# Will this change to a Trainium2 kernel pass its check?

The kernel runs 4 model parts in a row (eva02, gmlpl, whispd, pythia410) on the 8 cores of one Trainium2 chip. It is written with Tile and Bass and kept as a source tree under src/, which a build step joins into one file. The check builds it, runs it in the instruction-level simulator with the race detector on, and compares the outputs with a reference. The source before the change passes.

## The change

~~~diff
--- a/src/common/constants.py
+++ b/src/common/constants.py
@@ -10,11 +10,18 @@
         self.power = zone.take("power", [128, 1], F32)
         self.ones = zone.take("ones_row", [1, 128], BF16)
         self.prime = zone.take("prime", [1, 1], F32)
+        self.many = zone.take("ones_rows", [32, 128], BF16)
+        self.even = zone.take("even", [32, 16], BF16)
+        self.odd = zone.take("odd", [1, 16], BF16)
         nc.gpsimd.memset(self.ident32[:], 1.0)
         nc.gpsimd.affine_select(out=self.ident32[:], in_=self.ident32[:], pattern=[[-1, 128]], compare_op=Alu.is_equal, fill=0.0, base=0, channel_multiplier=1)
         nc.vector.tensor_copy(self.ident[:], self.ident32[:])
         nc.vector.memset(self.ones[:], 1.0)
         nc.vector.memset(self.power[:], -0.5)
+        nc.vector.memset(self.many[:], 1.0)
+        for tile, first in ((self.even, 0), (self.odd, 1)):
+            nc.vector.memset(tile[:], 0.0)
+            nc.vector.memset(tile[:, first::2], 1.0)
         self.picks, self.own = {}, {}
         for a, width, at in ((16, 80, 32), (12, 12, 0), (6, 6, 0)):
             wide = zone.take(f"pick{a}", [8 * a, width], BF16)
--- a/src/common/own.py
+++ b/src/common/own.py
@@ -15,10 +15,10 @@
         for h in range(2):
             mm = env.nc.tensor.matmul(ps[h], lhsT=lhs, rhs=rhs[:, ps.cols(h)], start=i == 0, stop=False)
     return s.pe(mm)
-def add_rows(env, s, k, ps, land, n, a):
+def add_rows(env, s, k, ps, land, n, a, picks=None):
     for b in range(n):
         for h in range(2):
-            mm = env.nc.tensor.matmul(ps[h], lhsT=pick(k, n, b, a), rhs=land[:, b, ps.cols(h)], start=False, stop=b == n - 1)
+            mm = env.nc.tensor.matmul(ps[h], lhsT=picks[:, b, :] if picks else pick(k, n, b, a), rhs=land[:, b, ps.cols(h)], start=False, stop=b == n - 1)
     return [s.pe(mm)] * 2
 def sum_rows(env, s, k, ps, land, n, a, seeds):
     seed_rows(env, s, ps, seeds)
--- a/src/eva02/ffn.py
+++ b/src/eva02/ffn.py
@@ -33,16 +33,21 @@
         t = s.act(nc.scalar.activation(out=p.silu[i % 2][:], in_=self.env.arena.pair(self.pair_of[i], c.FF)[:, 0, :], func=Act.Silu))
         s.keep(t, p.silu[i % 2])
         return t
-    def multiply(self, i, silu):
+    def product(self, i, silu):
         nc, p, w, s = self.env.nc, self.p, self.w, self.s
         ps = self.env.arena.pair(self.pair_of[i], c.FF)
         wait(nc.vector, silu)
         hid = s.dve(nc.vector.tensor_tensor(out=w.hid[:, i, :], in0=ps[:, 1, :], in1=p.silu[i % 2][:], op=Alu.mult))
-        wait(nc.vector, hid)
-        st = s.dve(nc.vector.bn_stats(out=w.hst[:, i, :], in_=w.hid[:, i, :]))
         s.keep(hid, self.env.arena.pairs[self.pair_of[i]], p.silu[i % 2])
+        return hid
+    def statistics(self, i, hid):
+        w, s = self.w, self.s
+        wait(self.env.nc.vector, hid)
+        st = s.dve(self.env.nc.vector.bn_stats(out=w.hst[:, i, :], in_=w.hid[:, i, :]))
         s.keep(st, w.hid, w.hst)
         return st
+    def multiply(self, i, silu):
+        return self.statistics(i, self.product(i, silu))
     def activate(self, i):
         return self.multiply(i, self.silu(i))
 class LastSlot:
@@ -68,25 +73,26 @@
         t = s.dve(env.nc.vector.tensor_scalar(out=w.hid[:, i, :], in0=w.hid[:, i, :], scalar1=w.mv[:, i, 0:1], scalar2=w.mv[:, i, 1:2], op0=Alu.subtract, op1=Alu.mult))
     s.keep(t, w.mv, w.hid)
     return t
-def norm_hidden(env, s, p, k, w, mv_ready, banks, free=None):
-    nc, a = env.nc, env.arena
-    t = normalize(env, s, w, mv_ready)
-    wait(nc.tensor, t, free)
-    ready = []
+def turn_hidden(env, s, p, k, w, i, bank, ready, on_act):
+    nc, cols = env.nc, slice(i * 128, (i + 1) * 128)
+    ps = env.arena.bank16(bank, c.FFK * 128, c.FFW).rearrange("p (j n) -> p j n", j=c.FFK)
+    wait(nc.tensor, ready, s.used.get(bank))
     for j in range(c.FFK):
-        ps = a.bank16(banks[j], w.n * 128, c.FFW)
-        for i in range(w.n):
-            tr = nc.tensor.transpose(ps[:, i * 128:(i + 1) * 128], w.hid[:, i, j * c.FFW:(j + 1) * c.FFW], k.ident[:])
-        t = s.pe(tr)
-        if j == 1:
+        tr = nc.tensor.transpose(ps[:, j, :], w.hid[:, i, j * c.FFW:(j + 1) * c.FFW], k.ident[:])
+    t = s.pe(tr)
+    s.keep(t, w.hid, k.ident)
+    out = []
+    for j in range(c.FFK):
+        gain = p.cols2("g_hid", j)
+        if on_act:
             wait(nc.scalar, t)
-            ready.append(s.act(nc.scalar.activation(out=w.hidt[:, j, :], in_=ps, func=Act.Identity, scale=p.cols2("g_hid", j), bias=p.cols2("b_hid", j))))
+            out.append(s.act(nc.scalar.activation(out=w.hidt[:, j, cols], in_=ps[:, j, :], func=Act.Identity, scale=gain)))
         else:
             wait(nc.vector, t)
-            ready.append(s.dve(nc.vector.tensor_scalar(out=w.hidt[:, j, :], in0=ps, scalar1=p.cols2("g_hid", j), scalar2=p.cols2("b_hid", j), op0=Alu.mult, op1=Alu.add)))
-    s.keep(s.now("pe"), w.hid, k.ident)
-    s.keep(ready, w.hidt, *a.homes(banks))
-    return ready
+            out.append(s.dve(nc.vector.tensor_scalar(out=w.hidt[:, j, cols], in0=ps[:, j, :], scalar1=gain, scalar2=None, op0=Alu.mult)))
+    s.used[bank] = out
+    s.keep(out, w.hidt, p.cols2.cols, *env.arena.homes([bank]))
+    return out
 def down_slot(env, s, p, w, i, pair, ready, free=None):
     nc, a = env.nc, env.arena
     ps = a.pair(pair)
--- a/src/eva02/own.py
+++ b/src/eva02/own.py
@@ -1,12 +1,13 @@
 from concourse.mybir import AluOpType as Alu
 from src.common.arena import BF16
-from src.common.norm import row_apply_parts, row_stats
-from src.common.own import Halves, add_rows, seed_rows
+from src.common.norm import power, row_apply_parts, row_stats
+from src.common.own import Halves, add_rows, pick, seed_rows
 from src.common.section import wait
 from src.eva02 import config as c
 def high(x):
     return x[:].bitcast(BF16)[:, 1::2]
-def seed_attention(env, s, p, k, w, pair):
+def seed_attention(env, s, p, k, w, pair, free=None):
+    wait(env.nc.tensor, free)
     t = seed_rows(env, s, Halves(env.arena, pair, w.own, 512), [(k.ones[:, :w.own], p.brow[0]), (k.ident[:w.own, :w.own], w.xo)])
     s.keep(t, w.xo, p.brow[0], k.ident, k.ones)
 def sum_attention(env, s, k, w, pair):
@@ -32,17 +33,56 @@
 def low(env, s, w):
     t = s.pool(env.nc.gpsimd.tensor_tensor(out=w.xo[:], in0=w.x1[:], in1=high(w.x1), op=Alu.subtract))
     s.keep(t, w.x1, w.xo)
+def scale(env, s, p, k, w, bank):
+    nc, n = env.nc, w.own
+    mean, r, shift = (w.mv[:, i:i + 1] for i in range(3))
+    t = power(env, s, r, c.EPS, k.power[:n], s.dve(nc.vector.bn_aggr(out=w.mv[:, 0:2], in_=w.st_own[:])))
+    s.keep(t, w.st_own, k.power)
+    wait(nc.vector, t)
+    s.dve(nc.vector.tensor_scalar(out=w.diag[:, 0, :], in0=k.ident[:n, :n], scalar1=r, scalar2=None, op0=Alu.mult))
+    wait(nc.vector, s.dve(nc.vector.tensor_scalar(out=shift, in0=mean, scalar1=r, scalar2=-1.0, op0=Alu.mult, op1=Alu.mult)))
+    t = s.dve(nc.vector.tensor_scalar(out=w.diag[:, 1, :], in0=k.ident[:n, :n], scalar1=shift, scalar2=None, op0=Alu.mult))
+    s.keep(t, w.mv)
+    rows, lin = env.arena.bank(bank, n), env.arena.bank(bank, 64 + n, 16)[:, 64:]
+    wait(nc.tensor, t, s.used.get(bank))
+    nc.tensor.matmul(rows, lhsT=k.many[:n, :], rhs=w.diag[:, 0, :], start=True, stop=True)
+    nc.tensor.matmul(lin, lhsT=k.even[:n, :], rhs=w.diag[:, 1, :], start=True, stop=False)
+    t = s.pe(nc.tensor.matmul(lin, lhsT=k.odd[:], rhs=k.ones[:, :n], start=False, stop=True))
+    s.keep(t, w.diag, k.many, k.even, k.odd, k.ones)
+    wait(nc.vector, t)
+    for b in range(w.n):
+        s.dve(nc.vector.tensor_tensor(out=w.pick[:, b, :], in0=pick(k, w.n, b), in1=rows, op=Alu.mult))
+    t = s.used[bank] = s.dve(nc.vector.tensor_copy(w.lin[:], lin))
+    s.keep(t, w.pick, w.lin, k.picks[16][0], *env.arena.homes([bank]))
+def gain_and_bias(env, s, p, k, banks, free):
+    nc, a = env.nc, env.arena
+    wait(nc.vector, free)
+    for i, name in enumerate(("g_hid", "b_hid")):
+        u = s.dve(nc.vector.tensor_copy(p.gbcol[:, :, i], p.cols2.block(name, c.FFK)[:c.FFW, :]))
+    s.keep(u, p.cols2.cols)
+    wait(nc.tensor, u, free, *[s.used.get(bank) for bank in banks])
+    for h, bank in enumerate(banks):
+        for j in range(c.FFK):
+            mm = nc.tensor.matmul(a.bank(bank, 512, 2), lhsT=p.gbcol[:, j, :], rhs=p.wdown[:, j, h * 512:(h + 1) * 512], start=j == 0, stop=j == c.FFK - 1)
+        t = s.pe(mm)
+        wait(nc.scalar, t)
+        u = s.used[bank] = s.act(nc.scalar.copy(p.gbrow[:, h * 512:(h + 1) * 512], a.bank(bank, 512, 2)))
+        s.keep(u, *a.homes([bank]))
+    s.keep(t, p.gbcol, p.wdown)
+    s.keep(u, p.gbrow)
 def seed_ffn(env, s, p, k, w, pair, whole):
     eye = k.ident[:32, :32]
-    seeds = [(k.ones[:, :32], p.brow[1])] + [(eye, high(w.x1)), (eye, w.xo)] * whole
+    seeds = [(k.ones[:, :32], p.brow[1])]
+    if whole:
+        seeds += [(eye, high(w.x1)), (eye, w.xo), (w.lin[:], p.gb)]
     t = seed_rows(env, s, Halves(env.arena, pair, 32, 512), seeds)
     s.keep(t, p.brow[1], k.ones, env.arena.pairs[pair])
     if whole:
-        s.keep(t, w.x1, w.xo, k.ident)
+        s.keep(t, w.x1, w.xo, w.lin, p.gb, k.ident)
 def sum_ffn(env, s, k, w, pair):
-    ps = Halves(env.arena, pair, 32, 512)
-    ticks = add_rows(env, s, k, ps, w.land, 2, 16)
-    s.keep(ticks[-1], w.land, k.picks[16][0])
+    ps, picks = Halves(env.arena, pair, 32, 512), getattr(w, "pick", None)
+    ticks = add_rows(env, s, k, ps, w.land, 2, 16, picks)
+    s.keep(ticks[-1], w.land, picks or k.picks[16][0])
     return ps, ticks
 def add_residual(env, s, w, ps, ticks, rows=slice(0, 32)):
     for h in range(2):
--- a/src/eva02/plan.py
+++ b/src/eva02/plan.py
@@ -43,6 +43,9 @@
         self.wo = t("e_wo", [128, c.D])
         env.eva_part_end = {}
         self.w = {w: Wave(env, a["wave_" + w], k, w) for w in c.WAVES}
+        self.gbcol = t("e_gbcol", [c.FFW, c.FFK, 2])
+        self.gbrow = a["wave_a"].take("e_gbrow", [2, c.D])
+        self.gb = a["wave_a"].take("e_gb", [16, c.D])
         self.cols = Columns(env, a["main"], "e", 6, [(n, s("eva02_" + n), 128) for n in ("b_q", "b_k", "b_v")])
 class Wave:
     def __init__(self, env, zone, k, w):
@@ -63,9 +66,16 @@
         self.ln = NormBuffers(zone, f"e_ln2_{w}", own, c.D, k.power)
         self.hid = t(f"e_hid_{w}", [128, n, c.FF])
         self.hst = t(f"e_hst_{w}", [128, n, STATS], F32)
-        self.st_rows = t(f"e_str_{w}", [n * STATS, 128], F32)
-        self.st_all = landing(zone, f"e_sta_{w}", n)
-        self.mv = t(f"e_mv_{w}", [128, n, 2], F32)
+        if w == "a":
+            self.st_own = t("e_st_own", [own, 8, STATS], F32)
+            self.mv = t("e_mv_a", [own, 3], F32)
+            self.diag = t("e_diag", [own, 2, own])
+            self.pick = t("e_pick", [128, n, own])
+            self.lin = t("e_lin", [16, own])
+        else:
+            self.st_rows = t(f"e_str_{w}", [n * STATS, 128], F32)
+            self.st_all = landing(zone, f"e_sta_{w}", n)
+            self.mv = t(f"e_mv_{w}", [128, n, 2], F32)
         self.hidt = t(f"e_hidt_{w}", [c.FFW, c.FFK, n * 128])
         self.out = env.arena["link"].take(f"e_out_{w}", [own, c.D])
 
--- a/src/eva02/steps.py
+++ b/src/eva02/steps.py
@@ -76,17 +76,12 @@
 def low(env, p, wave):
     with Section(env, f"eva_low_{wave}") as s:
         own.low(env, s, p.w[wave])
-def gate_slots(env, s, k, p, w, slots, pair_of=(0, 1, 0), extra=None, beside=None):
+def gate_slots(env, s, k, p, w, slots, pair_of=(0, 1, 0)):
     pairs = env.arena.pairs
     prime(env, s, k, Act.Silu)
     g = ffn.Gate(env, s, p, k, w, {i: pair_of[i] for i in slots})
-    ready = None
     if 0 in slots:
-        def ahead():
-            g.biases()
-            if extra:
-                extra()
-        ready = turn_slots(env, s, k, w.rows, w.ht, (4, 5, 6), p.cols2, "g_m", "b_m", (1, 3, 5), g.block, extra=ahead)
+        ready = turn_slots(env, s, k, w.rows, w.ht, (4, 5, 6), p.cols2, "g_m", "b_m", (1, 3, 5), g.block, extra=g.biases)
         s.keep(ready[-3:], pairs[2], pairs[3])
         s.keep(ready, p.cols2.cols)
     else:
@@ -94,46 +89,41 @@
         for kt in range(c.KT):
             g.block(kt)
     for i in slots:
-        st = g.activate(i)
-    if beside:
-        beside()
-    if w.n - 1 in slots:
-        t = shared_stats.turn_out(env, s, k, w.hst, w.st_rows, 6, st, ready)
-        s.keep(t, pairs[3])
+        g.activate(i)
 def gate(env, k, p, wave, slots, pair_of):
     with Section(env, f"eva_gate_{wave}") as s:
         gate_slots(env, s, k, p, p.w[wave], slots, pair_of)
-def gate_and_seeds(env, k, p, pair):
-    with Section(env, "eva_gate_b") as s:
-        gate_slots(env, s, k, p, p.w["b"], [0], extra=lambda: own.seed_ffn(env, s, p, k, p.w["a"], pair, True))
 def gate_last(env, last):
     with Section(env, "eva_gate_last") as s:
         last.start(s)
         env.rank_on(env.nc.vector)
-def gate_and_sums(env, k, p, pair):
-    w = p.w["b"]
+def gate_and_down(env, k, p, pair):
+    w, wb, pairs = p.w["a"], p.w["b"], env.arena.pairs
     with Section(env, "eva_gate_a") as s:
-        def seeds():
-            own.seed_attention(env, s, p, k, w, pair)
-            warm(env, s, k, 4)
-        gate_slots(env, s, k, p, p.w["a"], range(2), beside=seeds)
-        s.keep(own.sum_attention(env, s, k, w, pair), env.arena.pairs[pair])
-def down(env, k, p, wave, slots=None, idle=0):
-    w, pairs = p.w[wave], env.arena.pairs
-    slots = range(w.n) if slots is None else slots
-    with Section(env, f"eva_down_{wave}") as s:
-        warm(env, s, k, idle)
-        ready = None
-        if 0 in slots:
-            ps_done, mv = shared_stats.collect(env, s, k, w.st_all, w.mv, w.n, 6, c.EPS)
-            s.keep(ps_done, pairs[3])
-            env.fill.put(s, 2)
-            ready = ffn.norm_hidden(env, s, p, k, w, mv, (4, 5, 6), ps_done)
-            s.keep(s.now("act"), p.cols2.cols)
-            warm(env, s, k, 1)
-        used = {}
-        for i in slots:
-            used[i] = ffn.down_slot(env, s, p, w, i, i % 2, ready, used.get(i - 2))
+        prime(env, s, k, Act.Silu)
+        g = ffn.Gate(env, s, p, k, w, {0: 0, 1: 1})
+        ready = turn_slots(env, s, k, w.rows, w.ht, (4, 5, 6), p.cols2, "g_m", "b_m", (1, 3, 5), g.block, extra=g.biases)
+        s.keep(ready[-3:], pairs[2], pairs[3])
+        s.keep(ready, p.cols2.cols)
+        s.used[6] = ready
+        own.seed_attention(env, s, p, k, wb, pair, ready)
+        silu = [g.silu(i) for i in range(2)]
+        hid, turned = [], []
+        for i in range(2):
+            hid.append(g.product(i, silu[i]))
+            turned.append(ffn.turn_hidden(env, s, p, k, w, i, (6, 7)[i], hid[i], on_act=i == 1))
+        for i in range(2):
+            g.statistics(i, hid[i])
+            ffn.down_slot(env, s, p, w, i, i, turned[i], hid[i])
+        s.keep(own.sum_attention(env, s, k, wb, pair), pairs[pair])
+        own.gain_and_bias(env, s, p, k, (6, 7), turned)
+def scale(env, k, p):
+    with Section(env, "eva_scale") as s:
+        env.fill.put(s, 1)
+        own.scale(env, s, p, k, p.w["a"], 6)
+def seeds(env, k, p, pair):
+    with Section(env, "eva_seeds") as s:
+        own.seed_ffn(env, s, p, k, p.w["a"], pair, True)
 def collect_hidden(env, k, p, wave):
     w = p.w[wave]
     with Section(env, f"eva_norm_{wave}") as s:
--- a/src/schedule.py
+++ b/src/schedule.py
@@ -63,26 +63,27 @@
     with meet(env, "b", eb.land[:]) as m:
         eva.attend(env, pipe)
         m.scatter(eb.part[:], a=16)
-    with meet(env, "a", ea.st_all[:]) as m:
-        eva.gate_and_sums(env, k, e, 2)
-        m.gather(ea.st_rows[:], stats_of(ea.st_all))
+    with meet(env, "a", ea.st_own[:], ea.land[:]) as m:
+        eva.gate_and_down(env, k, e, 2)
+        m.scatter(ea.hst[:], "R (S a) b s -> S (b a) R s", a=16)
+        m.scatter(ea.part[:], a=16)
     eva.low(env, e, "a")
-    with meet(env, "b", eb.rows[0][:]) as m:
+    with meet(env, "b", e.gb[:], eb.rows[0][:]) as m:
+        m.gather(e.gbrow[:], whisp.TO_ALL)
         eva.own_norm(env, k, e, "b", 2)
         m.gather(eb.xn[0][:], SPREAD, a=16)
     env.fill.urge(g.cols.piece(env, k.ident))
-    eva.pieces(env, k, 4, (1, 7, 6, 0))
-    with meet(env, "a", ea.land[:]) as m:
-        eva.down(env, k, e, "a")
-        m.scatter(ea.part[:], a=16)
+    eva.scale(env, k, e)
+    eva.pieces(env, k, 2, (7, 0))
+    eva.seeds(env, k, e, 1)
     gload.wout(env, g, stream, after=ea.land)
-    eva.gate_and_seeds(env, k, e, 1)
     with meet(env, "a", *[r[:] for r in ga.rows]) as m:
         eva.finish(env, k, e, "a", 1, OwnNorm(env, ga))
         for part in ga.xn:
             m.gather(part[:], SPREAD, a=16)
     with meet(env, "b", env.y0[0:2]) as m:
         m.gather(ea.out[:], TO_DRAM, a=16)
+    eva.gate(env, k, e, "b", [0], (0, 2))
     last = LastSlot(env, e, k, eb, 1)
     with meet(env, "a", eb.st_all[:], ga.st_all[:]) as m:
         eva.gate(env, k, e, "b", [1], (0, 2))
~~~

## Review

The diff moves the hidden normalisation of eva02's wave a after the down projection and adds tiles taken from wave_a, main and a constants zone. The diff's new code calls arena.bank with three arguments and bank16 and homes. How do the arena's banks, pairs and zones lie, and what do these methods return?

~~~text
$ cat -n src/common/arena.py | sed -n '1,80p'
1	from concourse import mybir
2	BF16, F32, U8 = mybir.dt.bfloat16, mybir.dt.float32, mybir.dt.uint8
3	WIDTH = {BF16: 2, F32: 4, U8: 1}
4	BASE = 16512
5	TOP = 229312
6	HOME = (0, 0, 1, 1, 2, 2, 3, 4)
7	class Zone:
8	    def __init__(self, nc, name, start, end):
9	        self.nc, self.name, self.start, self.end, self.at, self.high = nc, name, start, end, start, start
10	    def take(self, name, shape, dtype=BF16):
11	        size = WIDTH[dtype]
12	        for n in shape[1:]:
13	            size *= n
14	        size = (size + 31) // 32 * 32
15	        assert self.at + size <= self.end, f"zone {self.name}: {name} needs {size} bytes, {self.end - self.at} left"
16	        tensor = self.nc.alloc_sbuf_tensor_at(name, list(shape), dtype, offset=self.at)
17	        self.at += size
18	        self.high = max(self.high, self.at)
19	        return tensor
20	    def rewind(self, to=None):
21	        self.at = self.start if to is None else to
22	class Arena:
23	    def __init__(self, nc, zones):
24	        self.nc = nc
25	        assert nc.sbuf_base <= BASE
26	        self.slab = nc.alloc_sbuf_tensor("arena", [128, TOP - nc.sbuf_base], U8)
27	        at, self.zones = BASE, {}
28	        for name, size in zones:
29	            self.zones[name] = Zone(nc, name, at, at + size)
30	            at += size
31	        assert at <= TOP, f"zones reach {at - TOP} bytes past the end"
32	        self.pairs = [nc.alloc_psum_tensor(f"banks{i}", [128, 1 + (i < 3), 512], F32) for i in range(5)]
33	    def __getitem__(self, name):
34	        return self.zones[name]
35	    def homes(self, banks):
36	        return [self.pairs[i] for i in sorted({HOME[b] for b in banks})]
37	    def bank(self, i, n=512, rows=128):
38	        return self.pairs[HOME[i]][:rows, i % 2 if i < 6 else 0, :n]
39	    def bank16(self, i, n=1024, rows=128):
40	        return self.pairs[HOME[i]][:].bitcast(BF16)[:rows, i % 2 if i < 6 else 0, :n]
41	    def pair(self, i, n=512, rows=128):
42	        return self.pairs[i][:rows, :, :n]
~~~

The lines show bank 6 in pair 3 and bank 7 in pair 4, one tensor each, and that Zone.take asserts room. The diff adds e_gbrow and e_gb to wave_a, e_gbcol through t, and wave tiles. Where are the eva02 tiles placed, in which zones, and who rewinds them?

~~~text
$ cat -n src/eva02/plan.py | sed -n '1,75p'
1	from src.common.arena import F32
2	from src.common.columns import Columns
3	from src.common.norm import NormBuffers, STATS
4	from src.common.shared_stats import landing
5	from src.eva02 import config as c
6	class Plan:
7	    def __init__(self, env, k):
8	        a, s = env.arena, env.src
9	        t = a["front"].take
10	        self.x = [t(f"e_x{i}", [128, c.D]) for i in range(c.SLOTS)]
11	        self.xn = [t(f"e_xn{i}", [128, c.D]) for i in range(c.SLOTS)]
12	        self.ht = t("e_ht", [128, c.KT, c.TOKENS])
13	        self.wk, self.wq, self.wv = (t(f"e_w{n}", [128, c.KT, c.COLS]) for n in "kqv")
14	        self.cs = t("e_cs", [128, 2, c.SLOTS, 32])
15	        self.csx = t("e_csx", [128, 2, c.SLOTS, 128])
16	        self.ga16 = t("e_ga16", [128, 2, c.KT])
17	        self.ga = t("e_ga", [128, 2, c.KT], F32)
18	        self.raw = t("e_rawk", [128, c.TOKENS])
19	        self.ln1 = [NormBuffers(a["front"], f"e_ln1_{i}", 128, c.D, k.power) for i in range(c.SLOTS)]
20	        self.turnsin = [t("e_turnsin0", [128, c.TOKENS])]
21	        a["front"].rewind()
22	        self.wgu = t("e_wgu", [128, c.KT, 2, c.FF])
23	        self.wdown = t("e_wdown", [c.FFW, c.FFK, c.D])
24	        t = a["main"].take
25	        self.brow = [None, t("e_brow1", [1, c.D])]
26	        self.bgu = t("e_bgu", [1, 2, c.FF])
27	        self.silu = [t(f"e_silu{i}", [128, c.FF]) for i in range(2)]
28	        vec = [(n, s("eva02_" + n), 128) for n in ("g_m", "b_m")] + [(n, s("eva02_" + n), c.FFW) for n in ("g_hid", "b_hid")]
29	        self.cols2 = Columns(env, a["main"], "e2", 6, vec)
30	        env.main_free = a["main"].at
31	        self.brow[0] = t("e_brow0", [1, c.D])
32	        self.cos = t("e_cos", [128, c.TOKENS])
33	        self.sin = t("e_sin", [128, c.TOKENS])
34	        self.rot = t("e_rot", [128, 128])
35	        self.turnsin.append(t("e_turnsin1", [128, 384]))
36	        self.bq8 = t("e_bq8", [128, 1], F32)
37	        self.kk = t("e_kk", [128, c.TOKENS])
38	        self.v = t("e_v", [128, c.SLOTS, c.COLS])
39	        self.neg = [t(f"e_neg{i}", [128, 1], F32) for i in range(2)]
40	        self.sum = [t(f"e_sum{i}", [128, 1], F32) for i in range(2)]
41	        self.p = [t(f"e_p{i}", [128, c.TOKENS]) for i in range(2)]
42	        self.pt = [t(f"e_pt{i}", [128, c.TOKENS]) for i in range(2)]
43	        self.wo = t("e_wo", [128, c.D])
44	        env.eva_part_end = {}
45	        self.w = {w: Wave(env, a["wave_" + w], k, w) for w in c.WAVES}
46	        self.cols = Columns(env, a["main"], "e", 6, [(n, s("eva02_" + n), 128) for n in ("b_q", "b_k", "b_v")])
47	class Wave:
48	    def __init__(self, env, zone, k, w):
49	        t, n, own = zone.take, len(c.WAVES[w]), c.own_rows(w)
50	        self.name, self.slots, self.own, self.n = w, c.WAVES[w], own, n
51	        self.land = t(f"e_land_{w}", [128, n, c.D])
52	        parts, width = range(c.PARTS[w]), c.D // c.PARTS[w]
53	        self.rows = [t(f"e_rows{i}_{w}", [128, n, width]) for i in parts]
54	        self.ht = t(f"e_ht2_{w}", [128, c.KT, n * 128])
55	        self.part = t(f"e_part_{w}", [128, n, c.D])
56	        env.eva_part_end[w] = zone.at
57	        self.raw = t(f"e_raw_{w}", [128, n * 128])
58	        self.q = t(f"e_q_{w}", [128, n * 128])
59	        self.mixt = t(f"e_mixt_{w}", [128, n * 128])
60	        self.xo = t(f"e_xo_{w}", [own, c.D])
61	        self.x1 = t(f"e_x1_{w}", [own, c.D], F32)
62	        self.xn = [t(f"e_xn2{i}_{w}", [own, width]) for i in parts]
63	        self.ln = NormBuffers(zone, f"e_ln2_{w}", own, c.D, k.power)
64	        self.hid = t(f"e_hid_{w}", [128, n, c.FF])
65	        self.hst = t(f"e_hst_{w}", [128, n, STATS], F32)
66	        self.st_rows = t(f"e_str_{w}", [n * STATS, 128], F32)
67	        self.st_all = landing(zone, f"e_sta_{w}", n)
68	        self.mv = t(f"e_mv_{w}", [128, n, 2], F32)
69	        self.hidt = t(f"e_hidt_{w}", [c.FFW, c.FFK, n * 128])
70	        self.out = env.arena["link"].take(f"e_out_{w}", [own, c.D])
~~~

The hunks in src/schedule.py replace gate_and_sums by gate_and_down, drop the down and gate_and_seeds calls, add scale and seeds before finish, and put a gate call for wave b after it. What order, meets and zones does the schedule use around them?

~~~text
$ cat -n src/schedule.py | sed -n '1,80p'
1	from concourse import mybir
2	from concourse.mybir import dt
3	from src.common.constants import Constants
4	from src.common.env import Env
5	from src.common.exchange import SPREAD, STATS, meet
6	from src.common.shared_stats import pattern as stats_of
7	from src.common.stream import Stream
8	from src.common.warm import Fill
9	from src.eva02 import config as ec
10	from src.eva02 import load as eload
11	from src.eva02 import steps as eva
12	from src.eva02.attention import Pipeline
13	from src.eva02.ffn import LastSlot, normalize
14	from src.eva02.pieces import Pieces as EvaPieces
15	from src.eva02.plan import Plan as EvaPlan
16	from src.gmlpl import config as gc
17	from src.gmlpl import load as gload
18	from src.gmlpl import steps as gmlp
19	from src.gmlpl.enter import OwnNorm
20	from src.gmlpl.output import own_rows
21	from src.gmlpl.pieces import Enter, Pieces as GmlpPieces
22	from src.gmlpl.plan import Plan as GmlpPlan
23	from src.pythia410 import cache as pcache
24	from src.pythia410 import config as pc
25	from src.pythia410 import load as pload
26	from src.pythia410 import steps as pythia
27	from src.pythia410.plan import Plan as PythiaPlan
28	from src.whispd import config as wc
29	from src.whispd import enter as wenter
30	from src.whispd import load as wload
31	from src.whispd import steps as whisp
32	from src.whispd.plan import Plan as WhispPlan
33	from src.whispd.source import Source
34	ZONES = (("const", 1792), ("front", 43520), ("main", 22528), ("wave_a", 33920), ("wave_b", 44288), ("side", 58496), ("link", 8192))
35	ORDERED = {mybir.EngineType.PE, mybir.EngineType.Activation, mybir.EngineType.DVE, mybir.EngineType.Pool}
36	TO_DRAM = "R (b a) d -> S b (R a) d"
37	def program(env, k, stream, e, g, w, q):
38	    ea, eb, ga, gb = e.w["a"], e.w["b"], g.w["a"], g.w["b"]
39	    pipe = Pipeline(env, e, k, 2)
40	    e.cols2.clear(env)
41	    w.cols.clear(env)
42	    eload.first(env, e, stream)
43	    wload.mask(env, w)
44	    wload.small(env, w, stream, e.cols2.loads())
45	    wload.source(env, w, stream)
46	    eload.second(env, e, stream)
47	    eva.project(env, k, e, pipe)
48	    Source(env, w, k, env.fill)
49	    eload.third(env, e, stream)
50	    wload.ffn_weights(env, w, stream)
51	    with meet(env, "a", ea.land[:]) as m:
52	        eva.attend(env, pipe, 4, turn_over=(e.cols2, w.cols))
53	        m.scatter(ea.part[:], a=16)
54	    gload.win(env, g, stream, after=ea.land)
55	    k.select(env)
56	    with meet(env, "a", *[r[:] for r in ea.rows]) as m:
57	        eva.attend(env, pipe, 3)
58	        eva.own_rows(env, k, e, pipe)
59	        for part in ea.xn:
60	            m.gather(part[:], SPREAD, a=16)
61	    gload.rows(env, g, stream, after=ea.rows[-1])
62	    wload.attention_weights(env, w, stream)
63	    with meet(env, "b", eb.land[:]) as m:
64	        eva.attend(env, pipe)
65	        m.scatter(eb.part[:], a=16)
66	    with meet(env, "a", ea.st_all[:]) as m:
67	        eva.gate_and_sums(env, k, e, 2)
68	        m.gather(ea.st_rows[:], stats_of(ea.st_all))
69	    eva.low(env, e, "a")
70	    with meet(env, "b", eb.rows[0][:]) as m:
71	        eva.own_norm(env, k, e, "b", 2)
72	        m.gather(eb.xn[0][:], SPREAD, a=16)
73	    env.fill.urge(g.cols.piece(env, k.ident))
74	    eva.pieces(env, k, 4, (1, 7, 6, 0))
75	    with meet(env, "a", ea.land[:]) as m:
76	        eva.down(env, k, e, "a")
77	        m.scatter(ea.part[:], a=16)
78	    gload.wout(env, g, stream, after=ea.land)
79	    eva.gate_and_seeds(env, k, e, 1)
80	    with meet(env, "a", *[r[:] for r in ga.rows]) as m:
~~~

The plan puts wgu and wdown in front, Wave tiles other than out (taken from link) in wave_a and wave_b, and marks main_free after cols2; schedule line 34 gives the zone sizes. Apart from the rewind of front at line 21, it does not show who reuses these zones. What follows line 80 of the schedule?

~~~text
$ cat -n src/schedule.py | sed -n '80,159p'
80	    with meet(env, "a", *[r[:] for r in ga.rows]) as m:
81	        eva.finish(env, k, e, "a", 1, OwnNorm(env, ga))
82	        for part in ga.xn:
83	            m.gather(part[:], SPREAD, a=16)
84	    with meet(env, "b", env.y0[0:2]) as m:
85	        m.gather(ea.out[:], TO_DRAM, a=16)
86	    last = LastSlot(env, e, k, eb, 1)
87	    with meet(env, "a", eb.st_all[:], ga.st_all[:]) as m:
88	        eva.gate(env, k, e, "b", [1], (0, 2))
89	        eva.gate_last(env, last)
90	        gmlp.project_in(env, k, g, "a", last)
91	        m.gather(eb.st_rows[:], stats_of(eb.st_all))
92	        m.gather(ga.st_rows[:], stats_of(ga.st_all))
93	    wenter.residual_rows(env, w)
94	    wload.output_weights(env, w, stream, "o", after=ga.st_all)
95	    pload.down(env, q, stream, 0)
96	    gmlp.project_main(env, k, g, "a")
97	    eva.collect_hidden(env, k, e, "b")
98	    down = EvaPieces(env, e, k, eb)
99	    down.down(env.fill)
100	    with meet(env, "a", w.land[:, 0, :], ga.land[:], w.xb[:], env.y1[0:2], eb.land[:, 0:2, :], w.mg[:]) as m:
101	        gmlp.mix(env, k, g, lambda s: normalize(env, s, eb, None))
102	        m.scatter(g.part3[:], whisp.TO_OWNERS, a=wc.OWN)
103	        gmlp.partials(env, k, g)
104	        m.scatter(ga.part[:], a=16)
105	        whisp.enter_rows(env, k, w, g.bout, 1)
106	        m.gather(w.y1[:], whisp.TO_ALL)
107	        eva.pieces(env, k, 2, (7, 5))
108	        gmlp.finish(env, k, g, "a", ea.out, 1)
109	        m.gather(ga.out[:], TO_DRAM, a=16)
110	        whisp.self_norm(env, k, w)
111	        m.scatter(eb.part[:, 0:2, :], a=16)
112	        whisp.self_attend(env, k, w)
113	        eva.store(env, ea)
114	        pload.keys(env, q, stream, pcache.CHUNKS[:3], after=w.xn)
115	        m.gather(w.mix[:], STATS)
116	    down.rest(env.fill)
117	    enter = Enter(env, g, k, gb)
118	    with meet(env, "a", gb.rows[0][:], w.pays[:]) as m:
119	        norm = OwnNorm(env, gb)
120	        eva.finish(env, k, e, "b", 2, norm)
121	        whisp.cross_enter(env, k, w, lambda s: norm.apply(s, eb.out, None))
122	        m.gather(gb.xn[0][:], SPREAD, a=16)
123	        whisp.cross_attend(env, k, w)
124	        m.scatter(w.pay[:], "R (S a) n -> S a R n", a=wc.OWN)
125	    wload.output_weights(env, w, stream, "co", after=w.mixt)
126	    pload.keys(env, q, stream, pcache.CHUNKS[3:])
127	    pload.down(env, q, stream, 1)
128	    pload.attention_weights(env, q, stream, after=w.pays)
129	    with meet(env, "a", w.xn[:]) as m:
130	        whisp.join(env, k, w, enter)
131	        m.gather(w.xn2[:], whisp.TO_ALL)
132	    pload.up(env, q, stream, after=w.xn)
133	    pload.values(env, q, stream, 1)
134	    pload.bias_rows(env, q, stream)
135	    gmlp.store(env, ga)
136	    eva.columns(env, k, q.cols)
137	    pythia.turn_keys(env, k, q, pcache.CHUNKS[:3], warmers=3)
138	    with meet(env, "a", gb.st_all[:], w.land[:, 0, :], eb.land[:, 2:3, :], w.y[:]) as m:
139	        m.gather(gb.st_rows[:], stats_of(gb.st_all))
140	        whisp.feed_forward(env, k, w, lambda s: pcache.clear(env, s, q))
141	        m.scatter(w.pd[:], whisp.TO_OWNERS, a=wc.OWN)
142	        m.scatter(eb.part[:, 2:3, :], a=16)
143	        whisp.seed_finish(env, k, w)
144	        gmlp.norm_gate(env, k, g, "b")
145	        pythia.turn_keys(env, k, q, pcache.CHUNKS[3:], (4, 5), (0, 1, 2))
146	        whisp.finish(env, k, w)
147	        m.gather(w.y2own[:], whisp.TO_ALL)
148	    pload.values(env, q, stream, 0, after=w.y)
149	    with meet(env, "b", env.y0[2:5]) as m:
150	        eva.finish_rest(env, k, e, 1)
151	        m.gather(eb.out[:], TO_DRAM, a=16)
152	    pcache.tables(env, q)
153	    GmlpPieces(env, g, k, gb).output(env.fill)
154	    eva.pieces(env, k, 3)
155	    with meet(env, "a", gb.land[:], q.land[:, 0, :], env.y1[2:4], q.y[:]) as m:
156	        pythia.tokens(env, k, q, w.y)
157	        eva.pieces(env, k, len(env.fill.left))
158	        m.scatter(gb.part[:], a=16)
159	        whisp.store(env, w)
~~~

The diff takes new tiles from zones of fixed size. Which takes, rewinds, zone positions, eva_part_end and main_free uses does the whole of src hold, and where does TO_ALL come from?

~~~text
$ grep -rnE 'rewind\(|eva_part_end|main_free|\.at\b|TO_ALL|alloc_sbuf|\["(const|link|main|front|side|wave_a|wave_b)"\]' src
src/gmlpl/plan.py:10:        t = a["front"].take
src/gmlpl/plan.py:11:        env.gmlp_weights = a["front"].at
src/gmlpl/plan.py:14:        at = a["front"].at
src/gmlpl/plan.py:16:        env.gmlp_positions = at, a["front"].at
src/gmlpl/plan.py:21:        t = a["link"].take
src/gmlpl/plan.py:28:        self.cols = Columns(env, a["link"], "g", 6, vec)
src/gmlpl/plan.py:30:            a["wave_" + w].rewind()
src/gmlpl/plan.py:31:        self.w = {w: Wave(env, a["wave_" + w], k, w, env.eva_part_end[w]) for w in c.WAVES}
src/gmlpl/plan.py:32:        self.part3 = a["wave_a"].take("g_part3", [96, c.D])
src/gmlpl/plan.py:50:        zone.rewind(max(zone.at, clear))
src/schedule.py:106:        m.gather(w.y1[:], whisp.TO_ALL)
src/schedule.py:131:        m.gather(w.xn2[:], whisp.TO_ALL)
src/schedule.py:147:        m.gather(w.y2own[:], whisp.TO_ALL)
src/schedule.py:165:        m.gather(q.yown[:], whisp.TO_ALL)
src/schedule.py:174:        k = Constants(env, env.arena["const"])
src/schedule.py:177:        env.block_diagonal = env.arena["wave_a"].end - 9216
src/common/arena.py:9:        self.nc, self.name, self.start, self.end, self.at, self.high = nc, name, start, end, start, start
src/common/arena.py:15:        assert self.at + size <= self.end, f"zone {self.name}: {name} needs {size} bytes, {self.end - self.at} left"
src/common/arena.py:16:        tensor = self.nc.alloc_sbuf_tensor_at(name, list(shape), dtype, offset=self.at)
src/common/arena.py:17:        self.at += size
src/common/arena.py:18:        self.high = max(self.high, self.at)
src/common/arena.py:20:    def rewind(self, to=None):
src/common/arena.py:21:        self.at = self.start if to is None else to
src/common/arena.py:26:        self.slab = nc.alloc_sbuf_tensor("arena", [128, TOP - nc.sbuf_base], U8)
src/whispd/plan.py:8:        t = a["side"].take
src/whispd/plan.py:11:        env.whisp_kept = a["side"].at
src/whispd/plan.py:15:        at = a["side"].at
src/whispd/plan.py:18:        env.whisp_source = at, a["side"].at
src/whispd/plan.py:23:        at = a["side"].at
src/whispd/plan.py:26:        a["side"].rewind(at)
src/whispd/plan.py:29:        at = env.whisp_outputs = a["side"].at
src/whispd/plan.py:32:        end = a["side"].at
src/whispd/plan.py:33:        a["side"].rewind(at)
src/whispd/plan.py:36:        assert a["side"].at == end
src/whispd/plan.py:42:        self.cols = Columns(env, a["side"], "w", 7, vec)
src/whispd/plan.py:46:        zone = env.arena["main"]
src/whispd/plan.py:47:        zone.rewind(env.main_free)
src/whispd/plan.py:49:        at = zone.at
src/whispd/plan.py:51:        zone.rewind(at)
src/whispd/plan.py:53:        after = zone.at
(82 lines in all)
~~~

The grep shows gmlpl/plan.py rewinding the wave zones and placing tiles from eva_part_end, and schedule.py line 177 setting block_diagonal 9216 bytes below the end of wave_a. TO_ALL is used as whisp.TO_ALL in the schedule, its definition not shown. Which gmlpl tiles fall on the late eva tiles of wave_a, such as the new pick, lin and gb?

~~~text
$ cat -n src/gmlpl/plan.py | sed -n '1,75p'
1	from concourse import bass
2	from src.common.arena import F32
3	from src.common.columns import Columns
4	from src.common.norm import NormBuffers, STATS
5	from src.common.shared_stats import landing
6	from src.gmlpl import config as c
7	class Plan:
8	    def __init__(self, env, k):
9	        a, s = env.arena, env.src
10	        t = a["front"].take
11	        env.gmlp_weights = a["front"].at
12	        self.win = t("g_win", [128, c.KT, 2, c.CH])
13	        self.wout = t("g_wout", [128, c.CK, c.D])
14	        at = a["front"].at
15	        self.wpos = t("g_wpos", [128, c.TILES, c.TOKENS])
16	        env.gmlp_positions = at, a["front"].at
17	        self.wt = t("g_wt", [128, c.TILES, c.TOKENS])
18	        self.gs = t("g_gs", [128, c.CH])
19	        self.bs = t("g_bs", [128, c.CH])
20	        self.v = [t(f"g_v{i}", [128, c.CH]) for i in range(c.TILES)]
21	        t = a["link"].take
22	        self.bv = t("g_bv", [1, c.CH])
23	        self.bpos = t("g_bpos", [1, c.TOKENS])
24	        self.bout = t("g_bout", [1, c.D])
25	        me = env.rank_on(env.nc.sync)
26	        vec = [(n, s("gmlpl_" + n + "0"), 128) for n in ("g_a", "b_a")]
27	        vec += [("b_u", env.ins["gmlpl_b_in0"][bass.ds(me * c.CH, c.CH)], 128)]
28	        self.cols = Columns(env, a["link"], "g", 6, vec)
29	        for w in c.WAVES:
30	            a["wave_" + w].rewind()
31	        self.w = {w: Wave(env, a["wave_" + w], k, w, env.eva_part_end[w]) for w in c.WAVES}
32	        self.part3 = a["wave_a"].take("g_part3", [96, c.D])
33	class Wave:
34	    def __init__(self, env, zone, k, w, clear):
35	        t, n = zone.take, len(c.WAVES[w])
36	        self.name, self.tiles, self.n = w, c.WAVES[w], n
37	        self.tokens = slice(self.tiles[0] * 128, self.tiles[-1] * 128 + 128)
38	        parts, width = range(c.PARTS[w]), c.D // c.PARTS[w]
39	        self.xn = [t(f"g_xn{i}_{w}", [c.OWN, width]) for i in parts]
40	        self.part = t(f"g_part_{w}", [128, n, c.D])
41	        self.out = t(f"g_out_{w}", [c.OWN, c.D])
42	        self.ln = NormBuffers(zone, f"g_ln_{w}", c.OWN, c.D, k.power)
43	        self.rows = [t(f"g_rows{i}_{w}", [128, n, width]) for i in parts]
44	        self.ht = t(f"g_ht_{w}", [128, c.KT, n * 128])
45	        self.land = t(f"g_land_{w}", [128, n, c.D])
46	        self.u = t(f"g_u_{w}", [128, c.CK, n * 128])
47	        self.vst = t(f"g_vst_{w}", [128, n, STATS], F32)
48	        self.st_rows = t(f"g_str_{w}", [n * STATS, 128], F32)
49	        self.st_all = landing(zone, f"g_sta_{w}", n)
50	        zone.rewind(max(zone.at, clear))
51	        self.mv = t(f"g_mv_{w}", [128, n, 2], F32)
~~~

The gmlpl tiles begin at the start of wave_a, and line 50 moves the takes after it (mv, then part3) to eva_part_end or beyond; block_diagonal still has no reader shown. The new meets name e_st_own and e_land_a as destinations in one meet on stream a, and e_gb with the rows of wave b in the next on stream b. How do scatter, gather and the waits of a meet order the sends, and which pattern orders rows?

~~~text
$ cat -n src/common/exchange.py | sed -n '1,80p'
1	from contextlib import contextmanager
2	from src.common.env import GROUPS
3	SCATTER = "R (S a) b n -> S (R a) b n"
4	SPREAD = "R (b a) n -> S (R a) b n"
5	STATS = "R p f -> S p R f"
6	class Meeting:
7	    def __init__(self, cc, dsts):
8	        self.cc, self.left = cc, list(zip(dsts, cc.sems))
9	    def send(self, src, **word):
10	        dst, sem = self.left.pop(0)
11	        inc = self.cc.remote_dma_broadcast_einops(dst, src, remote_sem=sem, **word)
12	        self.cc.wait_inc(sem, inc, acquire=[dst])
13	    def gather(self, src, pattern, **sizes):
14	        self.send(src, repeat=pattern, sizes=sizes or None)
15	    def scatter(self, src, pattern=SCATTER, **sizes):
16	        self.send(src, rearrange=pattern, sizes=sizes)
17	@contextmanager
18	def meet(env, stream, *dsts):
19	    with env.tc.collective(replica_groups=GROUPS, shared_outs=list(dsts), sems=len(dsts), stream=stream) as cc:
20	        yield Meeting(cc, dsts)
~~~

Sends take the destinations of a meet in order, so hst pairs with st_own and part with land. Whether e_gb is core-major depends on the TO_ALL pattern, and the sum of wave_a needs c.FF, c.FFK, PARTS, WAVES and the NormBuffers takes. What do these and the users of block_diagonal read?

~~~text
$ grep -rnE '^ *(TO_ALL|TO_OWNERS|[A-Z, ]*(FF|FFW|FFK|WAVES|PARTS|OWN|D|CK|CH|EPS|STATS)[A-Z, ]*) = |block_diagonal|zone\.take\(|class NormBuffers|def (power|own_rows|block|urge|put|landing)|zone.rewind|pick\(' src
src/gmlpl/config.py:2:D = 768
src/gmlpl/config.py:4:CH = 384
src/gmlpl/config.py:5:CK = CH // 128
src/gmlpl/config.py:9:EPS = 1e-5
src/gmlpl/config.py:10:WAVES = {"a": (0, 1), "b": (2, 3)}
src/gmlpl/config.py:11:OWN = 32
src/gmlpl/config.py:12:PARTS = {"a": 2, "b": 1}
src/gmlpl/config.py:13:SHARDS = {"gmlpl_g_s0": (ALL8,), "gmlpl_b_s0": (ALL8,), "gmlpl_w_out0": (ALL8, None)}
src/gmlpl/output.py:22:def own_rows(env, s, p, k, w, x, pair):
src/gmlpl/project.py:17:    def block(self, kt, ready=None):
src/gmlpl/plan.py:50:        zone.rewind(max(zone.at, clear))
src/schedule.py:35:ORDERED = {mybir.EngineType.PE, mybir.EngineType.Activation, mybir.EngineType.DVE, mybir.EngineType.Pool}
src/schedule.py:177:        env.block_diagonal = env.arena["wave_a"].end - 9216
src/common/norm.py:4:STATS = 6
src/common/norm.py:10:class NormBuffers:
src/common/norm.py:15:        self.st = zone.take(f"{name}_st", [rows, parts, STATS], F32)
src/common/norm.py:16:        self.mv = zone.take(f"{name}_mv", [rows, 2], F32)
src/common/norm.py:17:def power(env, s, x, eps, power, ready, busy=False):
src/common/warm.py:22:    def urge(self, work):
src/common/warm.py:24:    def put(self, s, n=1, banks=(BANK,), hold=False):
src/common/arena.py:3:WIDTH = {BF16: 2, F32: 4, U8: 1}
src/common/constants.py:8:        self.ident = zone.take("ident", [128, 128], BF16)
src/common/constants.py:9:        self.ident32 = zone.take("ident32", [128, 128], F32)
src/common/constants.py:10:        self.power = zone.take("power", [128, 1], F32)
src/common/constants.py:11:        self.ones = zone.take("ones_row", [1, 128], BF16)
src/common/constants.py:12:        self.prime = zone.take("prime", [1, 1], F32)
src/common/constants.py:20:            wide = zone.take(f"pick{a}", [8 * a, width], BF16)
src/common/constants.py:27:            self.own[a] = zone.take(f"own{a}", [8 * a, a], BF16)
src/common/constants.py:28:        self.half = zone.take("half", [96, 48], BF16)
src/common/columns.py:10:        self.rows = zone.take(f"{prefix}_rows", [n, 128], BF16)
src/common/columns.py:11:        self.cols = zone.take(f"{prefix}_cols", [128, n], F32)
src/common/columns.py:48:    def block(self, name, n):
src/common/own.py:2:def pick(k, n, b, a=16):
src/common/own.py:21:            mm = env.nc.tensor.matmul(ps[h], lhsT=pick(k, n, b, a), rhs=land[:, b, ps.cols(h)], start=False, stop=b == n - 1)
src/common/exchange.py:4:SPREAD = "R (b a) n -> S (R a) b n"
src/common/exchange.py:5:STATS = "R p f -> S p R f"
src/common/shared_stats.py:15:def landing(zone, name, n):
src/common/shared_stats.py:17:    return zone.take(name, [8 * cols, 128] if 8 * cols <= 128 else [cols, 8, 128], F32)
src/whispd/config.py:3:D = 768
src/whispd/config.py:7:OWN = 12
(94 lines in all)
~~~

The 40 printed lines show gmlpl sizes but not TO_ALL, and not the eva config. They show the constants takes: before the pick loop 256, 512, 32, 256 and 32 bytes, with 256, 32 and 32 added by the diff, against the const zone of 1792. How many own tiles and other takes follow in the loop, and does the sum fit?

~~~text
$ cat -n src/common/constants.py | sed -n '1,50p'
1	from concourse import bass
2	from concourse.mybir import AluOpType as Alu
3	from src.common.arena import BF16, F32
4	from src.common.env import AX
5	class Constants:
6	    def __init__(self, env, zone):
7	        nc = env.nc
8	        self.ident = zone.take("ident", [128, 128], BF16)
9	        self.ident32 = zone.take("ident32", [128, 128], F32)
10	        self.power = zone.take("power", [128, 1], F32)
11	        self.ones = zone.take("ones_row", [1, 128], BF16)
12	        self.prime = zone.take("prime", [1, 1], F32)
13	        nc.gpsimd.memset(self.ident32[:], 1.0)
14	        nc.gpsimd.affine_select(out=self.ident32[:], in_=self.ident32[:], pattern=[[-1, 128]], compare_op=Alu.is_equal, fill=0.0, base=0, channel_multiplier=1)
15	        nc.vector.tensor_copy(self.ident[:], self.ident32[:])
16	        nc.vector.memset(self.ones[:], 1.0)
17	        nc.vector.memset(self.power[:], -0.5)
18	        self.picks, self.own = {}, {}
19	        for a, width, at in ((16, 80, 32), (12, 12, 0), (6, 6, 0)):
20	            wide = zone.take(f"pick{a}", [8 * a, width], BF16)
21	            self.picks[a] = (wide, at)
22	            if width > a:
23	                nc.vector.memset(wide[:], 0.0)
24	            with nc.allow_low_precision("0 and 1 only"):
25	                nc.vector.tensor_reduce(out=wide[:, at:at + a], in_=self.ident[:8 * a, :8 * a].rearrange("p (r j) -> p j r", r=8), axis=AX.X, op=Alu.add)
26	        for a in (12, 6):
27	            self.own[a] = zone.take(f"own{a}", [8 * a, a], BF16)
28	        self.half = zone.take("half", [96, 48], BF16)
29	    def select(self, env):
30	        nc = env.nc
31	        me = env.rank_on(nc.gpsimd)
32	        for a, tile in self.own.items():
33	            nc.gpsimd.tensor_copy(tile[:], self.ident[:8 * a, bass.ds(me * a, a)])
34	        nc.gpsimd.tensor_copy(self.half[:], self.ident[:96, bass.ds(me // 4 * 48, 48)])
~~~

The loop takes 160, 32 and 32 bytes, then two own tiles of 32 and half of 96: 1088+320+224+64+96 is 1792, exactly the zone, so const fits. Still open are TO_ALL, block_diagonal and the eva config. What do those lines read, along with the fill bank line?

~~~text
$ grep -rnE '^(TO_ALL|TO_OWNERS) = |block_diagonal|^(D|KT|FF|FFW|FFK|WAVES|PARTS|EPS|COLS|BANK|[A-Z, ]*) = [^"]*[0-9].*|def own_rows|cols2\b|return wide|self\.(sq|bias|xn|rs|gb|g|b) = zone.take' src
src/gmlpl/config.py:2:D = 768
src/gmlpl/config.py:3:KT = D // 128
src/gmlpl/config.py:4:CH = 384
src/gmlpl/config.py:5:CK = CH // 128
src/gmlpl/config.py:6:INNER = 3072
src/gmlpl/config.py:7:TILES = 4
src/gmlpl/config.py:8:TOKENS = 128 * TILES
src/gmlpl/config.py:9:EPS = 1e-5
src/gmlpl/config.py:11:OWN = 32
src/gmlpl/output.py:22:def own_rows(env, s, p, k, w, x, pair):
src/schedule.py:40:    e.cols2.clear(env)
src/schedule.py:44:    wload.small(env, w, stream, e.cols2.loads())
src/schedule.py:52:        eva.attend(env, pipe, 4, turn_over=(e.cols2, w.cols))
src/schedule.py:177:        env.block_diagonal = env.arena["wave_a"].end - 9216
src/common/norm.py:4:STATS = 6
src/common/warm.py:2:BANK = 7
src/common/arena.py:3:WIDTH = {BF16: 2, F32: 4, U8: 1}
src/common/arena.py:4:BASE = 16512
src/common/arena.py:5:TOP = 229312
src/common/arena.py:6:HOME = (0, 0, 1, 1, 2, 2, 3, 4)
src/common/stream.py:1:RING = 12
src/common/env.py:4:CORES = 8
src/common/own.py:4:    return wide[:, at - a * b:at - a * b + a * n]
src/whispd/self_attention.py:9:BANKS = (4, 5, 0)
src/whispd/config.py:3:D = 768
src/whispd/config.py:4:KT = D // 128
src/whispd/config.py:5:T = 96
src/whispd/config.py:6:HALF = 48
src/whispd/config.py:7:OWN = 12
src/whispd/config.py:8:HEADS = 3
src/whispd/config.py:9:HD = 64
src/whispd/config.py:11:GROUPS = ((0, 128), (128, 64))
src/whispd/config.py:12:SRC = 768
src/whispd/config.py:13:ST = SRC // 128
src/whispd/config.py:14:FF = 384
src/whispd/config.py:15:FK = FF // 128
src/whispd/config.py:16:PAY = COLS // 2 + 6
src/whispd/config.py:17:EPS = 1e-5
src/whispd/config.py:18:MASK = -1e30
src/whispd/plan.py:80:        t, start = zone.take, env.block_diagonal
(80 lines in all)
~~~

The printed lines name one reader, whispd/plan.py line 80, and BANK 7 in warm.py; TO_ALL and the eva config did not show and stay open. The earlier grep also put main.rewind(main_free) at lines 46-53 of that file. Which whispd tiles are laid over e_gbcol in main and over e_gbrow and e_gb at the end of wave_a?

~~~text
$ cat -n src/whispd/plan.py | sed -n '40,99p'
40	        for n in ("b_q", "b_cq", "b_k", "b_ck"):
41	            vec += [(f"{n}{g}", env.ins["whispd_" + n][x:x + m], m) for g, (x, m) in enumerate(c.GROUPS)]
42	        self.cols = Columns(env, a["side"], "w", 7, vec)
43	        self.cols.scaled = "b_q0", 4, 0.125
44	        self.tokens(env, k)
45	    def tokens(self, env, k):
46	        zone = env.arena["main"]
47	        zone.rewind(env.main_free)
48	        t = zone.take
49	        at = zone.at
50	        self.mix = t("w_mix", [c.HALF, c.COLS])
51	        zone.rewind(at)
52	        self.pays = t("w_pays", [c.OWN, 8, c.PAY], F32)
53	        after = zone.at
54	        zone.rewind(at)
55	        self.x0 = t("w_x0", [c.OWN, c.D])
56	        self.y1 = t("w_y1", [c.OWN, c.D])
57	        zone.rewind(after)
58	        self.xn2 = t("w_xn2", [c.OWN, c.D])
59	        at = zone.at
60	        self.y = t("w_y", [c.T, c.D])
61	        env.whisp_y = at, zone.at
62	        zone.rewind(at)
63	        self.xb = t("w_xb", [c.T, c.D])
64	        self.xn = t("w_xn", [c.T, c.D])
65	        self.ln = [NormBuffers(zone, f"w_ln{i}", n, c.D, k.power) for i, n in enumerate((c.T, c.T, c.OWN))]
66	        self.ht = t("w_ht", [128, c.KT, c.T])
67	        self.q = [t(f"w_q{g}", [n, c.T]) for g, (_, n) in enumerate(c.GROUPS)]
68	        self.kt = [t(f"w_kt{g}", [n, c.T]) for g, (_, n) in enumerate(c.GROUPS)]
69	        self.v = t("w_v", [c.T, c.COLS])
70	        self.neg = t("w_neg", [c.T, c.HEADS], F32)
71	        self.sum = t("w_sum", [c.T, c.HEADS], F32)
72	        self.p = t("w_p", [c.HALF, c.HEADS, c.T])
73	        self.pt = t("w_pt", [c.T, c.HEADS, c.HALF])
74	        self.mixt = t("w_mixt", [128, c.KT, c.T])
75	        self.cmixt = t("w_cmixt", [128, c.KT, c.OWN])
76	        self.oh = t("w_oh", [c.OWN, c.D])
77	        self.ol = t("w_ol", [c.OWN, c.D])
78	        self.fm = t("w_fm", [c.OWN, 4, 24], F32)
79	        zone = env.arena["wave_a"]
80	        t, start = zone.take, env.block_diagonal
81	        zone.rewind(start)
82	        self.mg = t("w_mg", [c.HALF, 8, c.COLS])
83	        zone.rewind(start)
84	        self.cp = [t(f"w_cp{h}", [c.T, c.SRC]) for h in range(3)]
85	        self.cpt = [t(f"w_cpt{h}", [128, c.ST, c.T]) for h in range(2)]
86	        zone.rewind(start)
87	        self.share = t("w_share", [c.OWN, 24, c.OWN])
88	        zone.rewind(start)
~~~

The whispd lines answer it only in part: w_mg, w_cp and w_share start at block_diagonal, 9216 bytes below the wave_a end, and main is rewound to main_free, but which tiles reach e_gbcol, e_gbrow and e_gb is not worked out; w.mg first lands at schedule line 100. Another open point: gain_and_bias writes 512 columns at h*512 of tiles c.D wide. What are c.D, c.FF and c.FFK in eva02, and which lines use 512 or fill?

~~~text
$ grep -rnE '^(D|FF|FFW|FFK|KT|WAVES|SLOTS|PARTS|EPS)\b.* = |\b(512|384|256)\b|fill\.|def down_slot|used\[' src/eva02
src/eva02/config.py:2:SLOTS = len(ORDER)
src/eva02/config.py:4:D = 1024
src/eva02/config.py:5:KT = D // 128
src/eva02/config.py:9:FF = 336
src/eva02/config.py:10:FFK, FFW = 3, 112
src/eva02/config.py:11:EPS = 1e-6
src/eva02/config.py:12:PARTS = {"a": 2, "b": 1}
src/eva02/config.py:13:WAVES = {"a": (0, 1), "b": (2, 3, 4)}
src/eva02/front.py:152:        ps = a.bank(6 + i // 4, 512)[:, (i % 4) * 128:(i % 4 + 1) * 128]
src/eva02/plan.py:35:        self.turnsin.append(t("e_turnsin1", [128, 384]))
src/eva02/steps.py:21:        qa = front.Rotation(env, s, p, w.raw[:], w.q[:], slice(0, 256), a.bank(3, 256), p.turnsin[1][:, :256])
src/eva02/steps.py:22:        qb = front.Rotation(env, s, p, wb.raw[:], wb.q[:], slice(256, 640), a.bank(5, 384), p.turnsin[0][:, :384])
src/eva02/steps.py:53:        s.used[7] = t
src/eva02/steps.py:58:            env.fill.put(s, n, banks)
src/eva02/steps.py:130:            env.fill.put(s, 2)
src/eva02/steps.py:136:            used[i] = ffn.down_slot(env, s, p, w, i, i % 2, ready, used.get(i - 2))
src/eva02/steps.py:143:        env.fill.put(s, 1)
src/eva02/steps.py:164:        for cols in (slice(0, 512), slice(512, 1024)):
src/eva02/own.py:10:    t = seed_rows(env, s, Halves(env.arena, pair, w.own, 512), [(k.ones[:, :w.own], p.brow[0]), (k.ident[:w.own, :w.own], w.xo)])
src/eva02/own.py:13:    ticks = add_rows(env, s, k, Halves(env.arena, pair, w.own, 512), w.land, w.n, 16)
src/eva02/own.py:18:    ps = Halves(env.arena, pair, w.own, 512)
src/eva02/own.py:26:        env.fill.put(s, 2, (7, 4))
src/eva02/own.py:38:    t = seed_rows(env, s, Halves(env.arena, pair, 32, 512), seeds)
src/eva02/own.py:43:    ps = Halves(env.arena, pair, 32, 512)
src/eva02/own.py:54:    ps = Halves(env.arena, pair, 16, 512)
src/eva02/attention.py:65:        if u % 3 == 0 or self.env.fill.left:
src/eva02/attention.py:92:            self.env.fill.urge(self.rows.pop(0))
src/eva02/attention.py:94:        nc, p, ps, cols = self.nc, self.p, self.env.arena.bank(bank), slice(half * 512, half * 512 + 512)
src/eva02/attention.py:122:            self.env.fill.put(self.s) or warm(self.env, self.s, self.k, self.warmers)
src/eva02/attention.py:131:        self.env.fill.put(self.s)
src/eva02/attention.py:136:        self.env.fill.put(self.s, 2, (7, 6))
src/eva02/attention.py:139:            self.env.fill.urge(cols.piece(self.env, self.k.ident))
src/eva02/attention.py:141:        self.env.fill.put(self.s, len(columns), (6, 7))
src/eva02/attention.py:148:        self.env.fill.put(self.s, len(self.env.fill.first), (7, 6, 1, 0))
src/eva02/pieces.py:9:            fill.add(lambda s, bank, j=j: self.turn_hidden(s, bank, j))
src/eva02/pieces.py:12:                fill.add(lambda s, bank, i=i, h=h: self.down_half(s, bank, i, h), needs=i + h == 0)
src/eva02/pieces.py:15:            fill.add(lambda s, bank, h=h: self.down_half(s, bank, self.w.n - 1, h))
src/eva02/pieces.py:29:        nc, p, w, cols = self.nc, self.p, self.w, slice(h * 512, (h + 1) * 512)
src/eva02/ffn.py:63:        t = s.used[BANK] = shared_stats.turn_out(self.env, s, self.k, self.w.hst, self.w.st_rows, BANK, self.made, s.used.get(BANK))
src/eva02/ffn.py:90:def down_slot(env, s, p, w, i, pair, ready, free=None):
(43 lines in all)
~~~

The config gives D 1024, FF 336, FFK 3, FFW 112: both 512-column halves of gain_and_bias fit. TO_ALL, power, fill internals and turn_slots were not read. Does the changed kernel pass with these points open?

## Verdict

1. The change sends wave a's unnormalised down product with its statistics, then applies the row scale through w.pick and mean and bias through w.lin times e_gb.
2. Const: 1088 + 320 + 224 + 64 + 96 = 1792, exactly the zone (constants.py 8-28, schedule.py 34). Fits.
3. Wave_a: 26112 through xn, likely 96 for ln, 1344 hid, 64 hst, 192 st_own, 32 mv, 128 diag, 128 pick, 64 lin, 1536 hidt, 4096 gbrow and gb: 33792 of 33920. Fits.
4. PSUM: bank 6 is pair 3, bank 7 pair 4 (arena.py 6, 32-40). turn_hidden waits on s.used and hid; down_slot waits on hid before it overwrites pair i; gain_and_bias waits on turned; attention sums use pair 2. In scale, rows use columns 0-31 and lin columns 64-95.
5. Sends match destinations in order (exchange.py 8-12): hst to st_own, part to land, gbrow to gb. Scatter order (b a) agrees with SPREAD. TO_ALL was not read; likely core-major, which even and odd need.
6. whispd tiles start at block_diagonal, wave_a end minus 9216. w.mg lands in the meet at line 100, after eva.seeds, whose seed_ffn reads gb. The plan ends at line 88.
7. The heaviest risks are bf16 rounding of the row scale and fewer early fill pieces. Both stay open, likely harmless.

Forecast: passes.

## The check

~~~text
tile_stack_eva02_gmlpl_whispd_pythia410.py: 50 modules, 2869 lines
Relative error of output 0 in the simulator: 5.308e-03
Relative error of output 1 in the simulator: 6.410e-03
Relative error of output 2 in the simulator: 7.812e-03
Relative error of output 3 in the simulator: 8.293e-03
1 passed
~~~

## What the pass rests on

The changed kernel passed, with relative errors from 5.308e-03 to 8.293e-03. The diff's turn_hidden makes the tensor engine wait for ready, which gate_and_down passes as hid[i]. Do these lines show the product on the vector engine and the transpose of w.hid with no second wait between them?

~~~text
$ cat -n src/eva02/ffn.py | sed -n '30,109p'
30	    def silu(self, i):
31	        nc, p, s = self.env.nc, self.p, self.s
32	        wait(nc.scalar, self.done.get(i))
33	        t = s.act(nc.scalar.activation(out=p.silu[i % 2][:], in_=self.env.arena.pair(self.pair_of[i], c.FF)[:, 0, :], func=Act.Silu))
34	        s.keep(t, p.silu[i % 2])
35	        return t
36	    def product(self, i, silu):
37	        nc, p, w, s = self.env.nc, self.p, self.w, self.s
38	        ps = self.env.arena.pair(self.pair_of[i], c.FF)
39	        wait(nc.vector, silu)
40	        hid = s.dve(nc.vector.tensor_tensor(out=w.hid[:, i, :], in0=ps[:, 1, :], in1=p.silu[i % 2][:], op=Alu.mult))
41	        s.keep(hid, self.env.arena.pairs[self.pair_of[i]], p.silu[i % 2])
42	        return hid
43	    def statistics(self, i, hid):
44	        w, s = self.w, self.s
45	        wait(self.env.nc.vector, hid)
46	        st = s.dve(self.env.nc.vector.bn_stats(out=w.hst[:, i, :], in_=w.hid[:, i, :]))
47	        s.keep(st, w.hid, w.hst)
48	        return st
49	    def multiply(self, i, silu):
50	        return self.statistics(i, self.product(i, silu))
51	    def activate(self, i):
52	        return self.multiply(i, self.silu(i))
53	class LastSlot:
54	    def __init__(self, env, p, k, w, pair):
55	        self.env, self.p, self.k, self.w, self.pair, self.i = env, p, k, w, pair, w.n - 1
56	    def start(self, s):
57	        self.gate = Gate(self.env, s, self.p, self.k, self.w, {self.i: self.pair})
58	        self.gate.biases()
59	        for kt in range(c.KT):
60	            self.gate.block(kt)
61	        prime(self.env, s, self.k, Act.Silu)
62	        s.keep([self.gate.done[self.i], self.gate.silu(self.i)], self.env.arena.pairs[self.pair])
63	    def multiply(self, s):
64	        self.gate.s = s
65	        self.made = self.gate.multiply(self.i, None)
66	        return self.made
67	    def turn_out(self, s):
68	        t = s.used[BANK] = shared_stats.turn_out(self.env, s, self.k, self.w.hst, self.w.st_rows, BANK, self.made, s.used.get(BANK))
69	        s.keep(t, *self.env.arena.homes([BANK]))
70	def normalize(env, s, w, mv_ready):
71	    wait(env.nc.vector, mv_ready)
72	    for i in range(w.n):
73	        t = s.dve(env.nc.vector.tensor_scalar(out=w.hid[:, i, :], in0=w.hid[:, i, :], scalar1=w.mv[:, i, 0:1], scalar2=w.mv[:, i, 1:2], op0=Alu.subtract, op1=Alu.mult))
74	    s.keep(t, w.mv, w.hid)
75	    return t
76	def turn_hidden(env, s, p, k, w, i, bank, ready, on_act):
77	    nc, cols = env.nc, slice(i * 128, (i + 1) * 128)
78	    ps = env.arena.bank16(bank, c.FFK * 128, c.FFW).rearrange("p (j n) -> p j n", j=c.FFK)
79	    wait(nc.tensor, ready, s.used.get(bank))
80	    for j in range(c.FFK):
81	        tr = nc.tensor.transpose(ps[:, j, :], w.hid[:, i, j * c.FFW:(j + 1) * c.FFW], k.ident[:])
82	    t = s.pe(tr)
83	    s.keep(t, w.hid, k.ident)
84	    out = []
85	    for j in range(c.FFK):
86	        gain = p.cols2("g_hid", j)
87	        if on_act:
88	            wait(nc.scalar, t)
89	            out.append(s.act(nc.scalar.activation(out=w.hidt[:, j, cols], in_=ps[:, j, :], func=Act.Identity, scale=gain)))
90	        else:
91	            wait(nc.vector, t)
92	            out.append(s.dve(nc.vector.tensor_scalar(out=w.hidt[:, j, cols], in0=ps[:, j, :], scalar1=gain, scalar2=None, op0=Alu.mult)))
93	    s.used[bank] = out
94	    s.keep(out, w.hidt, p.cols2.cols, *env.arena.homes([bank]))
95	    return out
96	def down_slot(env, s, p, w, i, pair, ready, free=None):
97	    nc, a = env.nc, env.arena
98	    ps = a.pair(pair)
99	    wait(nc.tensor, free, ready)
100	    for h in range(2):
101	        for j in range(c.FFK):
102	            mm = nc.tensor.matmul(ps[:, h, :], lhsT=w.hidt[:, j, i * 128:(i + 1) * 128], rhs=p.wdown[:, j, h * 512:(h + 1) * 512], start=j == 0, stop=j == c.FFK - 1)
103	        t = s.pe(mm)
104	        if h:
105	            wait(nc.scalar, t)
106	            y = s.act(nc.scalar.copy(w.part[:, i, 512:1024], ps[:, 1, :]))
107	        else:
108	            wait(nc.vector, t)
109	            x = s.dve(nc.vector.tensor_copy(w.part[:, i, 0:512], ps[:, 0, :]))
~~~

The waits themselves come from section.py, imported in the diff's own.py hunk. How does wait treat None and several ticks?

~~~text
$ cat -n src/common/section.py | sed -n '1,80p'
1	from collections import namedtuple
2	Tick = namedtuple("Tick", "line n")
3	class Line:
4	    def __init__(self, tc, name, step=1):
5	        self.sem, self.step, self.n = tc.alloc_semaphore(name), step, 0
6	    def mark(self, inst):
7	        inst.then_inc(self.sem, self.step)
8	        self.n += self.step
9	        return Tick(self, self.n)
10	    @property
11	    def now(self):
12	        return Tick(self, self.n)
13	def flat(ticks):
14	    for t in ticks:
15	        if isinstance(t, (list, tuple)) and not isinstance(t, Tick):
16	            yield from flat(t)
17	        elif t is not None:
18	            yield t
19	def wait(engine, *ticks):
20	    top = {}
21	    for t in flat(ticks):
22	        if t.n > top.get(t.line, 0):
23	            top[t.line] = t.n
24	    for line, n in top.items():
25	        engine.wait_ge(line.sem, n)
26	class Section:
27	    def __init__(self, env, name):
28	        self.env, self.name, self.done = env, name, {}
29	        self.lines, self.kept, self.used, self.primed = env.lines, {}, {}, None
30	    def __enter__(self):
31	        for line in self.lines.values():
32	            line.n = 0
33	        self.guard = self.env.tc.tile_critical(name=self.name, done=self.done)
34	        self.guard.__enter__()
35	        return self
36	    def __exit__(self, *error):
37	        if error[0] is None:
38	            self.env.fill.settle(self)
39	            for (_, line), (ap, n) in self.kept.items():
40	                self.done.setdefault((line.sem, n), []).append(ap)
41	            for line in self.lines.values():
42	                if line.n:
43	                    self.done.setdefault((line.sem, line.n), [])
44	        return self.guard.__exit__(*error)
45	    def pe(self, inst):
46	        return self.lines["pe"].mark(inst)
47	    def act(self, inst):
48	        return self.lines["act"].mark(inst)
49	    def dve(self, inst):
50	        return self.lines["dve"].mark(inst)
51	    def pool(self, inst):
52	        return self.lines["pool"].mark(inst)
53	    def now(self, name):
54	        return self.lines[name].now
55	    def keep(self, ticks, *tensors):
56	        for tick in flat([ticks]):
57	            for tensor in tensors:
58	                key = tensor.name, tick.line
59	                if tick.n > self.kept.get(key, (None, 0))[1]:
60	                    self.kept[key] = tensor[:], tick.n
~~~

In ffn.py, product writes w.hid on the vector engine at line 40, the tensor engine reads it at line 81, and line 79 holds the wait. The function wait of section.py skips None and adds one wait per line, for its highest tick. What does the check report when ready is taken out of line 79?

In turn_hidden, ready is the tick of the product that writes w.hid[:, i, :] on the vector engine (ffn.py line 40). The wait at line 79 holds the tensor engine until that write is done. It replaces the wait on the normalised tiles that the old norm_hidden made. Without it, the transposes at line 81 follow the attention seeds on the tensor engine while silu and product still run on the others. They should read w.hid before or while it is written, with no order between write and read.

~~~diff
--- a/src/eva02/ffn.py
+++ b/src/eva02/ffn.py
@@ -76,7 +76,7 @@
 def turn_hidden(env, s, p, k, w, i, bank, ready, on_act):
     nc, cols = env.nc, slice(i * 128, (i + 1) * 128)
     ps = env.arena.bank16(bank, c.FFK * 128, c.FFW).rearrange("p (j n) -> p j n", j=c.FFK)
-    wait(nc.tensor, ready, s.used.get(bank))
+    wait(nc.tensor, s.used.get(bank))
     for j in range(c.FFK):
         tr = nc.tensor.transpose(ps[:, j, :], w.hid[:, i, j * c.FFW:(j + 1) * c.FFW], k.ident[:])
     t = s.pe(tr)
~~~

The build should accept the kernel. The simulator should then stop on e_hid_a, most likely with the race detector's RaceCondition between the vector write and the transpose read.

~~~text
tile_stack_eva02_gmlpl_whispd_pythia410.py: 50 modules, 2869 lines
E   concourse.bass_interp.WorkerRaceCondition: Worker process crashed during simulation: 1 (exit code 1), 2 (exit code 1), 3 (exit code 1), 4 (exit code 1), 5 (exit code 1), 6 (exit code 1), 7 (exit code 1), 8 (exit code 1)
E   Worker 1 raised bass_rust.RaceCondition: Single-core race (core 0)
E   READ(timed_kernel/e_hid_a_193) without proper synchronization with prior op WRITE(timed_kernel/e_hid_a_193) which is DVE instruction #102, but this READ is only synchronized with DVE instructions through #101.
E   Prior Instruction I-1473 : DVE TensorTensor wait:S[line_act]>=52 out=[dt.bfloat16@timed_kernel/e_hid_a_193_set:[[672, 128], [1, 336]]] in=[dt.float32@banks0_set+512:[[1024, 128], [1, 336]], dt.bfloat16@timed_kernel/e_silu0_158_set:[[336, 128], [1, 336]]] op=AluOpType.mult  update:S[line_dve]++1 layer=timed_kernel
E   Current Instruction I-1476 :  PE Matmult wait:S[line_act]>=51 out=[dt.bfloat16@banks3_set:[[1024, 112], [1, 128]]] in=[dt.bfloat16@timed_kernel/ident_96_set:[[128, 128], [1, 128]], dt.bfloat16@timed_kernel/e_hid_a_193_set:[[672, 128], [1, 112]]] start_tensor_calc=True stop_tensor_calc=True is_transpose=True tile_size=(128, 128) tile_position=(0, 0)  layer=timed_kernel
E   Prior WRITE AP: PhysicalAccessPattern(ap=[[672, 128], [1, 336]], offset=0, dtype=dt.bfloat16, dynamic_ap_info=None, memref='timed_kernel/e_hid_a_193', memsetref='timed_kernel/e_hid_a_193_set', shape_register=None, bass_ap=None)
E   Current READ AP: PhysicalAccessPattern(ap=[[672, 128], [1, 112]], offset=0, dtype=dt.bfloat16, dynamic_ap_info=None, memref='timed_kernel/e_hid_a_193', memsetref='timed_kernel/e_hid_a_193_set', shape_register=None, bass_ap=None)
E   Shadow view of prior WRITE:718
E   Shadow view of current READ:727
E   Prior Instruction Traceback:
E     File "test_sim_stack_eva02_gmlpl_whispd_pythia410.py", line 1161, in test_tile_stack_eva02_gmlpl_whispd_pythia410
E       _rtest()
E     File "test_sim_stack_eva02_gmlpl_whispd_pythia410.py", line 867, in test_tile_stack_eva02_gmlpl_whispd_pythia410
E       _ret = tile_stack_eva02_gmlpl_whispd_pythia410_kernel(tc, ins, outs)
E     File "src/main.py:9, in tile_stack_eva02_gmlpl_whispd_pythia410_kernel
E       schedule__run(tc, ins, outs)
E     File "src/schedule.py:181, in schedule__run
E       schedule__program(env, k, stream, e, g, w, q)
E     File "src/schedule.py:67, in schedule__program
E       eva02_steps__gate_and_down(env, k, e, 2)
E     File "src/eva02/steps.py:113, in eva02_steps__gate_and_down
E       hid.append(g.product(i, silu[i]))
E     File "src/eva02/ffn.py:40, in product
E       hid = s.dve(nc.vector.tensor_tensor(out=w.hid[:, i, :], in0=ps[:, 1, :], in1=p.silu[i % 2][:], op=eva02_ffn__Alu.mult))
E   Current Instruction Traceback:
E     File "test_sim_stack_eva02_gmlpl_whispd_pythia410.py", line 1161, in test_tile_stack_eva02_gmlpl_whispd_pythia410
E       _rtest()
E     File "test_sim_stack_eva02_gmlpl_whispd_pythia410.py", line 867, in test_tile_stack_eva02_gmlpl_whispd_pythia410
E       _ret = tile_stack_eva02_gmlpl_whispd_pythia410_kernel(tc, ins, outs)
E     File "src/main.py:9, in tile_stack_eva02_gmlpl_whispd_pythia410_kernel
E       schedule__run(tc, ins, outs)
E     File "src/schedule.py:181, in schedule__run
E       schedule__program(env, k, stream, e, g, w, q)
E     File "src/schedule.py:67, in schedule__program
E       eva02_steps__gate_and_down(env, k, e, 2)
E     File "src/eva02/steps.py:114, in eva02_steps__gate_and_down
E       turned.append(eva02_ffn__turn_hidden(env, s, p, k, w, i, (6, 7)[i], hid[i], on_act=i == 1))
E     File "src/eva02/ffn.py:81, in eva02_ffn__turn_hidden
E       tr = nc.tensor.transpose(ps[:, j, :], w.hid[:, i, j * eva02_config__FFW:(j + 1) * eva02_config__FFW], k.ident[:])
E   caused by RuntimeError: in instruction I-1476: OpDebugInfo(OpDebugInfoData { op_name: None, tensorizer_id: None, filename: Some("tile_stack_eva02_gmlpl_whispd_pythia410.py"), lineno: Some(676), bass_funcname: Some("eva02_ffn__turn_hidden"), kernel_name: Some("test_tile_stack_eva02_gmlpl_whispd_pythia410:timed_kernel"), 
E   (The other workers' errors are in this exception's `raised`, and on stderr.)
1 failed
~~~

## Why

In src/eva02/ffn.py, product writes a slot of w.hid on the vector engine (line 40) and turn_hidden transposes that slot on the tensor engine (line 81). The wait at line 79 carries the product's tick, hid[i]. The changed kernel passed with it. With ready taken out, worker 1 raised RaceCondition: the read of e_hid_a was synchronized with DVE instructions only through #101, while the write was #102. The runs do not isolate the bank waits, the tile placement, the TO_ALL row order or the bf16 scaling; the pass shows only that together they held. In these runs, transposing a slot of wave a's hidden tile held where the tensor engine waited for the vector engine's last write to that slot, and raced where that wait was gone.

Read before the verdict: src/common/arena.py:1-80, src/eva02/plan.py:1-75, src/schedule.py:1-80, src/schedule.py:80-159, src/gmlpl/plan.py:1-75, src/common/exchange.py:1-80, src/common/constants.py:1-50, src/whispd/plan.py:40-99.
